# Will this change to a Trainium2 kernel pass its check?

The kernel runs 3 model parts in a row (persimmon, moonl, qwen317) on the 8 cores of one Trainium2 chip. It is written with Tile and Bass and kept as a source tree under src/, which a build step joins into one file. The check builds it, runs it in the instruction-level simulator with the race detector on, and compares the outputs with a reference. The source before the change passes.

## The change

~~~diff
--- a/src/common/attend.py
+++ b/src/common/attend.py
@@ -3,7 +3,7 @@
 from src.common.order import Ring, Slot, hold
 Op, Act = mybir.AluOpType, mybir.ActivationFunctionType
 AX = mybir.AxisListType
-FIRST_FILLER = 5
+FIRST_FILLER = 8
 def place(mem, prefix, at, phases):
     for i in range(2):
         mem.place(f"{prefix}probs{i}", (128, 768), BF16, at + 1536 * i, phases)
--- a/src/ending.py
+++ b/src/ending.py
@@ -20,35 +20,34 @@
                 x.stack_rows(m.recv5[:, :WIDTH], out[112:128, :WIDTH])
             x.scatter(getattr(m, f"recv{t}")[:, :WIDTH], out[:, :WIDTH])
     with job.section():
-        normed = middle.norm_rows(job, middle.sum_rows(job, 2, sum_banks))
+        normed = middle.norm_rows(job, middle.sum_rows(job, 1, sum_banks))
         for i, fill in enumerate(left):
             fill(m.banks[i % 4])()
-        gate_up.blocks(0, range(2))
-        own = middle.flip(job, 2, normed, m.banks[4:6])
+        keep(job, m.banks[7], 4)
+        gate_up.blocks(0, range(1))
+        own = middle.flip(job, 1, normed, m.banks[4:6])
         middle.split_tokens(job, normed)
-    x.gather(m.group2[:], own[:])
+    x.gather(m.group1[:], own[:])
     with job.section():
-        gated = gate_up.blocks(0, range(2, HIDDEN_BLOCKS))
+        gate_up.blocks(0, range(1, 3))
+        summed = middle.sum_rows(job, 2, m.ring(4, 5, 6, 7))
+        gated = gate_up.blocks(0, range(3, HIDDEN_BLOCKS))
         job.result([m.group0], [gated])
         gate_up.blocks(1, range(2))
-        summed = middle.sum_rows(job, 3, m.ring(4, 5, 6, 7))
+        normed = middle.norm_rows(job, middle.root(job, summed))
         gated = gate_up.blocks(1, range(2, HIDDEN_BLOCKS))
         job.result([m.group1], [gated])
-        gate_up.blocks(2, range(2))
-        normed = middle.norm_rows(job, middle.root(job, summed))
-        gated = gate_up.blocks(2, range(2, HIDDEN_BLOCKS))
-        job.result([m.group2], [gated])
-        own = middle.flip(job, 3, normed, m.banks[4:6])
+        own = middle.flip(job, 2, normed, m.banks[4:6])
         enter.selections(job)
         prepare.tables(job)
-    x.gather(m.group3[:], own[:])
+    x.gather(m.group2[:], own[:])
     x.stack_rows(m.splits[:].rearrange("p j n -> p (j n)"), m.split_rows[16:32].rearrange("p j n -> p (j n)"))
     down(4, 0, 1)
     with job.section():
-        arrived = gate_up.blocks(3, range(1))
+        arrived = gate_up.blocks(2, range(1))
         qwen317_plan.load_weights(job, [arrived])
-        gated = gate_up.blocks(3, range(1, HIDDEN_BLOCKS))
-        job.result([m.group3], [gated])
+        gated = gate_up.blocks(2, range(1, HIDDEN_BLOCKS))
+        job.result([m.group2], [gated])
         copies = enter.pick(job, m.recv5, m.splits, banks)
         qwen317_plan.load_values(job, [gated])
     down(2)
@@ -71,7 +70,7 @@
     with job.tc.If(job.rank < 1):
         x.store(job.outs[1], pages, tiles)
     with job.section():
-        mixed = attend.values(job, m.banks[7], flip_bank)
+        mixed = attend.values(job, m.banks[7])
         tail.rows_out(job, 2, banks, slice(0, 1))
         finish.product(job, mixed, m.banks[5])
     x.gather(m.partials3[:], m.y3[:].rearrange("p (k c) -> p k c", k=1))
--- a/src/moonl/config.py
+++ b/src/moonl/config.py
@@ -4,7 +4,7 @@
 HIDDEN_BLOCKS = 4
 HALVES = ((0, 1, 2), (3, 4))
 ORDER = (0, 1, 4, 3, 2)
-GROUPS = ((0,), (1,), (4,), (3, 2))
+GROUPS = ((0, 1), (4,), (3, 2))
 HIDDEN_PLACES = {0: 0, 1: 1, 3: 2, 2: 3, 4: 4}
 EPS = 1e-6
 SCALE = 0.093819419
--- a/src/moonl/middle.py
+++ b/src/moonl/middle.py
@@ -7,13 +7,8 @@
 from src.moonl import enter
 from src.moonl.config import BLOCKS, EPS, WIDTH
 Op, Act = mybir.AluOpType, mybir.ActivationFunctionType
-PIECES = (
-    ((0, (0,), slice(0, 16)),),
-    ((0, (0, 1), slice(0, 32)),),
-    ((1, (1,), slice(0, 32)),),
-    ((1, (0,), slice(0, 16)), (0, (2,), slice(32, 48))),
-)
-FLIPPED = ((16, slice(None)), (32, slice(1, 2)), (32, slice(1, 2)), (48, slice(0, 3, 2)))
+PIECES = (((0, (0, 1), slice(0, 32)),), ((1, (1,), slice(0, 32)),), ((1, (0,), slice(0, 16)), (0, (2,), slice(32, 48))))
+FLIPPED = ((32, slice(None)), (32, slice(1, 2)), (48, slice(0, 3, 2)))
 def sum_rows(job, group, banks):
     m, summed = job.mem, []
     for half, tiles, part in PIECES[group]:
@@ -24,7 +19,7 @@
         places = [(j, r[:, :WIDTH]) for j, r in zip(tiles, received)]
         marks, read = fold(job, places, part.stop, range(WIDTH // 512), banks, x, res, None, part.start)
         job.result(received, [read])
-        if group == 3:
+        if group == 2:
             measured = enter.mean_square(job, part, res, marks)
         else:
             measured = enter.measure(job, part, res, marks, m.middle_normed)
@@ -38,10 +33,7 @@
     return [(part, res, measured) for part, res, _ in summed]
 def norm_rows(job, summed):
     job.touch(*(res for _, res, _ in summed))
-    marks = [enter.scale(job, part, res, measured, job.mem.middle_normed) for part, res, measured in summed]
-    if summed[0][1] is job.mem.res20:
-        job.tail_marks[0] = [*job.tail_marks[0], *marks]
-    return marks
+    return [enter.scale(job, part, res, measured, job.mem.middle_normed) for part, res, measured in summed]
 def flip(job, group, normed, banks):
     m, (rows, keep) = job.mem, FLIPPED[group]
     out = getattr(m, f"owngroup{group}")
--- a/src/moonl/plan.py
+++ b/src/moonl/plan.py
@@ -16,8 +16,9 @@
     put = mem.place
     put("tokens0", (128, 8, 12, 48), BF16, 24576, (5, 7))
     put("tokens1", (128, 8, 12, 32), BF16, 33792, (5, 7))
-    for g in range(4):
-        put(f"group{g}", (128, 8, 12, 32 if g == 3 else 16), BF16, 24576 + 3072 * g, (8, 9))
+    put("group0", (128, 8, 12, 32), BF16, 24576, (8, 9))
+    put("group1", (128, 8, 12, 16), BF16, 30720, (8, 9))
+    put("group2", (128, 8, 12, 32), BF16, 33792, (8, 9))
     put("latent0", (128, 8, 4, 48), BF16, 39936, (5, 7))
     put("latent1", (128, 8, 4, 32), BF16, 43008, (5, 7))
     put("v2", (128, 5, 256), BF16, 45056, (7, 8))
@@ -38,8 +39,9 @@
     put("ownlat0", (128, 4, 48), BF16, 194688, (5, 7))
     put("own1", (128, 12, 32), BF16, 195072, (5, 7))
     put("ownlat1", (128, 4, 32), BF16, 195840, (5, 7))
-    for g in range(4):
-        put(f"owngroup{g}", (128, 12, 32 if g == 3 else 16), BF16, 193536 + 384 * g, (8, 10))
+    put("owngroup0", (128, 12, 32), BF16, 193536, (8, 10))
+    put("owngroup1", (128, 12, 16), BF16, 194304, (8, 10))
+    put("owngroup2", (128, 12, 32), BF16, 194688, (8, 10))
     put("entry_normed", (48, 1536), BF16, 156672, (6, 7))
     put("middle_normed", (48, 1536), BF16, 130048, (8, 9))
     put("lat32", (48, 128), F32, 104448, (5, 7))
--- a/src/moonl/program.py
+++ b/src/moonl/program.py
@@ -8,22 +8,15 @@
             _, rows, copies = finish(steps)
             job.result([rows], copies)
         x.scatter(getattr(m, f"recv{t}")[:, :WIDTH], rows[:, :WIDTH])
-    tile(ORDER[0])
-    tile(ORDER[1])
+    for t in ORDER[:3]:
+        tile(t)
     with job.section():
         advance(steps, 1)
-        summed = middle.sum_rows(job, 0, m.ring(0, 4))
-    tile(ORDER[2])
-    with job.section():
-        own = middle.flip(job, 0, middle.norm_rows(job, summed), [m.banks[5], m.banks[2]])
-    x.gather(m.group0[:], own[:])
-    with job.section():
-        advance(steps, 1)
-        summed = middle.sum_rows(job, 1, m.ring(0, 4))
+        summed = middle.sum_rows(job, 0, m.ring(0, 2))
     tile(ORDER[3])
     with job.section():
-        own = middle.flip(job, 1, middle.norm_rows(job, summed), [m.banks[5], m.banks[2]])
-    x.gather(m.group1[:], own[:])
+        own = middle.flip(job, 0, middle.norm_rows(job, summed), m.banks[4:6])
+    x.gather(m.group0[:], own[:])
     tile(ORDER[4])
     assert next(steps, None) is None
 
--- a/src/moonl/tail.py
+++ b/src/moonl/tail.py
@@ -1,7 +1,6 @@
 from src.common.fold import fold
-from src.moonl.config import WIDTH
-PIECES = (((0, (0, 1), slice(0, 32)),), ((1, (1,), slice(0, 32)),), ((1, (0,), slice(0, 16)), (0, (2,), slice(32, 48))))
-TILES = ((0, 1), (4,), (3, 2))
+from src.moonl.config import GROUPS, WIDTH
+from src.moonl.middle import PIECES
 def rows_out(job, group, banks, which=slice(None)):
     m = job.mem
     for half, tiles, part in PIECES[group][which]:
@@ -12,7 +11,7 @@
         marks, read = fold(job, places, part.stop, range(WIDTH // 512), banks, res, out, None, part.start)
         job.result([out, *received], [*marks, read])
 def pages(job, groups):
-    m, tiles = job.mem, [(g, t) for g in groups for t in TILES[g]]
+    m, tiles = job.mem, [(g, t) for g in groups for t in GROUPS[g]]
     rows = [getattr(m, f"yrows{g}{t // 3}")[16 * (t % 3) : 16 * (t % 3) + 16, :] for g, t in tiles]
     return [t for _, t in tiles], [(getattr(m, f"leaf{t}"), r) for (_, t), r in zip(tiles, rows)]
 
--- a/src/qwen317/attend.py
+++ b/src/qwen317/attend.py
@@ -41,32 +41,29 @@
     return new
 def flip_weights(job, flip_bank, softened):
     m, pe, dve, V = job.mem, job.pe, job.dve, job.V
-    job.touch(m.p3, m.spread_p, m.table16, flip_bank.pair)
-    hold(pe, softened, flip_bank.free)
+    job.touch(m.p3, m.pT3, m.new3, m.stats3, m.table16, flip_bank.pair)
+    hold(dve, softened, job.inverse3)
+    s = lambda i: m.stats3[:, i : i + 1]
+    divided = V.tick(dve.tensor_scalar(m.p3[:], m.p3[:], s(12), None, Op.mult))
+    job.new3_ready = V.tick(dve.tensor_scalar(m.new3[:], job.ident[:ROWS, :ROWS], s(10), s(12), Op.mult, Op.mult))
+    hold(pe, divided, flip_bank.free)
     for j in range(PAST_BLOCKS):
         piece = flip_bank.b16[:, ROWS * j : ROWS * j + ROWS]
         last = pe.transpose(piece, m.p3[:, 128 * j : 128 * j + 128], job.ident[:ROWS, :ROWS])
-    flipped = job.P.tick(last)
-    hold(dve, flipped, job.cleared)
-    for j in range(PAST_BLOCKS):
-        flip_bank.free = V.tick(spread(job, m.spread_p[:, j], flip_bank.b16[:, ROWS * j : ROWS * j + ROWS]))
-def values(job, bank, flip_bank):
-    m, pe, dve, V = job.mem, job.pe, job.dve, job.V
-    job.touch(m.spread_p, m.vcache, m.mix3, m.mixr3, m.spread_o, m.v3, m.stats3, m.table16, bank.pair, flip_bank.pair)
-    hold(pe, flip_bank.free, bank.free, *job.vcache_marks)
-    out = bank.f32[:ROWS, :HEAD]
+    hold(dve, job.P.tick(last))
+    flip_bank.free = job.pT3_ready = V.tick(dve.tensor_copy(m.pT3[:], flip_bank.b16[:, : ROWS * PAST_BLOCKS]))
+def values(job, bank):
+    m, pe = job.mem, job.pe
+    job.touch(m.pT3, m.new3, m.vcache, m.v3, m.spread_o, bank.pair)
+    hold(pe, job.pT3_ready, job.new3_ready, bank.free, *job.vcache_marks)
+    out = bank.f32[:HEAD, :ROWS]
+    pe.matmul(out, m.v3[:], m.new3[:], start=True, stop=False)
     for b in range(SEQUENCES):
         for j in range(PAST_BLOCKS):
-            at = b * PAST_BLOCKS + j
-            last = pe.matmul(out, m.spread_p[:, j, b, :], m.vcache[:, b, j, :], start=at == 0, stop=at == 63)
-    full = job.P.tick(last)
-    hold(dve, full, job.inverse3)
-    bank.free = V.tick(dve.scalar_tensor_tensor(m.mix3[:], m.v3[:], m.stats3[:, 10:11], out, Op.mult, Op.add))
-    hold(dve, bank.free)
-    ready = V.tick(dve.tensor_scalar(m.mixr3[:], m.mix3[:], m.stats3[:, 12:13], None, Op.mult))
-    hold(pe, ready, flip_bank.free)
-    flipped = job.P.tick(pe.transpose(flip_bank.b16[:, :ROWS], m.mixr3[:], job.ident[:ROWS, :ROWS]))
-    hold(dve, flipped, job.output_cleared)
-    flip_bank.free = V.tick(finish.spread(job, flip_bank.b16[:, :ROWS]))
-    return flip_bank.free
+            at = ROWS * j + GROUP * b
+            ends = b == SEQUENCES - 1 and j == PAST_BLOCKS - 1
+            last = pe.matmul(out[:, GROUP * b : GROUP * b + GROUP], m.vcache[:, b, j, :], m.pT3[:, at : at + GROUP], start=False, stop=ends)
+    hold(job.dve, job.P.tick(last), job.output_cleared)
+    bank.free = job.V.tick(finish.spread(job, out))
+    return bank.free
 
--- a/src/qwen317/plan.py
+++ b/src/qwen317/plan.py
@@ -14,7 +14,8 @@
     put("spread_o", (128, 2, 8, 128), BF16, 106496, (11, 11))
     put("vcache", (128, 16, 4, 128), BF16, 73728, (10, 11))
     put("spread_q", (128, 16, 32), BF16, 98304, (10, 11))
-    put("spread_p", (128, 4, 16, 32), BF16, 99328, (10, 11))
+    put("pT3", (128, 128), BF16, 99328, (11, 11))
+    put("new3", (32, 32), BF16, 99584, (11, 11))
     put("gain3", (32, 2, 128), BF16, 206432, (8, 11))
     put("angles3", (32, 2, 64), BF16, 206944, (8, 11))
     put("turn3", (32, 2, 2, 128), F32, 207200, (8, 11))
@@ -29,15 +30,13 @@
     put("y2", (128, 256), BF16, 177664, (11, 11))
     put("h3T", (128, 16, 32), BF16, 131072, (11, 11))
     put("qk3", (32, 2, 128), F32, 132096, (11, 11))
-    put("v3", (32, 128), F32, 133120, (11, 11))
+    put("v3", (32, 128), BF16, 133120, (11, 11))
     put("turned3", (32, 2, 128), F32, 133632, (11, 11))
     put("crossed3", (32, 2, 128), F32, 134656, (11, 11))
     put("junk3", (32, 128), F32, 135680, (11, 11))
     put("qkr3", (32, 2, 128), BF16, 136192, (11, 11))
     put("stats3", (32, 16), F32, 136704, (11, 11))
     put("p3", (32, 512), BF16, 136768, (11, 11))
-    put("mix3", (32, 128), F32, 137792, (11, 11))
-    put("mixr3", (32, 128), BF16, 138304, (11, 11))
 def load_keys(job, after):
     m = job.mem
     job.touch(m.kcache)
--- a/src/qwen317/prepare.py
+++ b/src/qwen317/prepare.py
@@ -35,9 +35,7 @@
             pool.tensor_scalar(a, a, scale, None, Op.mult)
             job.turn3_ready = G.tick(pool.tensor_scalar(b, b, sign, None, Op.mult))
 def clear(job, after):
-    m, pool = job.mem, job.pool
-    job.touch(m.spread_q, m.spread_p)
-    hold(pool, *after)
-    pool.memset(m.spread_q[:], 0.0)
-    job.cleared = job.G.tick(pool.memset(m.spread_p[:], 0.0))
+    job.touch(job.mem.spread_q)
+    hold(job.pool, *after)
+    job.cleared = job.G.tick(job.pool.memset(job.mem.spread_q[:], 0.0))
 
--- a/src/schedule.py
+++ b/src/schedule.py
@@ -12,7 +12,7 @@
     m = job.mem
     buffers = [m.gathered0, m.gathered1, m.gathered2, m.tokens0, m.tokens1, m.latent0, m.latent1, m.partials3]
     buffers += m.numbered("recv", range(6)) + m.numbered("page", range(6)) + m.numbered("leaf", range(5))
-    buffers += m.numbered("group", range(4)) + [m.splits]
+    buffers += m.numbered("group", range(3)) + [m.splits]
     def begun(mark):
         persimmon_plan.load_down_rest(job, [mark])
         moonl_plan.load_projections(job, [mark])
@@ -21,7 +21,7 @@
         moonl_plan.load_attention(job, [mark])
     with job.tc.manual_schedule():
         opened = persimmon_program.opening(job, VECTORS)
-        with job.exchange.block([t[:] for t in buffers], sends=40):
+        with job.exchange.block([t[:] for t in buffers], sends=39):
             persimmon_program.attention_and_up(job, *opened, begun, raised)
             units, steps = handover.down_and_entry(job)
             units.fillers = ending.fillers(job)
~~~

## Review

The change merges row groups, drops one gather, places the new tiles pT3 and new3 in the old spread_p bytes and rewrites the qwen317 value product. In src/qwen317/attend.py, the home of flip_weights and values, which waits and shapes do the old functions use, and what does softened stand for there?

~~~text
$ cat -n src/qwen317/attend.py | sed -n '1,71p'
1	import concourse.bass as bass
2	from concourse import mybir
3	from src.common.order import hold
4	from src.qwen317 import finish
5	from src.qwen317.config import GROUP, HEAD, PAST, PAST_BLOCKS, ROWS, SEQUENCES
6	Op, Act, AX = mybir.AluOpType, mybir.ActivationFunctionType, mybir.AxisListType
7	def spread(job, dst, src):
8	    flat = dst.rearrange("p b c -> p (b c)")
9	    places = bass.AP(tensor=flat.tensor, offset=flat.offset, ap=[flat.ap[0], [34, SEQUENCES], [1, GROUP]])
10	    return job.dve.tensor_copy(places, src.rearrange("p (b g) -> p b g", g=GROUP))
11	def scores(job, bank, flip_bank):
12	    m, pe, dve = job.mem, job.pe, job.dve
13	    job.touch(m.qkr3, m.spread_q, m.kcache, m.junk3, m.stats3, m.table16, bank.pair, flip_bank.pair)
14	    hold(pe, job.qk3_ready, flip_bank.free)
15	    flipped = job.P.tick(pe.transpose(flip_bank.b16[:, :ROWS], m.qkr3[:, 0, :], job.ident[:ROWS, :ROWS]))
16	    hold(dve, flipped, job.cleared)
17	    flip_bank.free = job.V.tick(spread(job, m.spread_q[:], flip_bank.b16[:, :ROWS]))
18	    hold(dve, job.qk3_ready)
19	    product = job.V.tick(dve.tensor_tensor(m.junk3[:], m.qkr3[:, 0, :], m.qkr3[:, 1, :], Op.mult))
20	    hold(dve, product)
21	    job.new_score = job.V.tick(dve.tensor_reduce(m.stats3[:, 6:7], m.junk3[:], AX.X, Op.add))
22	    hold(pe, flip_bank.free, bank.free, *job.key_marks)
23	    for b in range(SEQUENCES):
24	        last = pe.matmul(bank.f32[:ROWS, :], m.spread_q[:, b, :], m.kcache[:, b, :], start=b == 0, stop=b == SEQUENCES - 1)
25	    return job.P.tick(last)
26	def soften(job, bank, scored):
27	    m, act, dve, V = job.mem, job.act, job.dve, job.V
28	    s = lambda i: m.stats3[:, i : i + 1]
29	    job.touch(m.p3, m.stats3)
30	    hold(dve, scored, job.new_score)
31	    last = V.tick(dve.tensor_reduce(s(7), bank.f32[:ROWS, :], AX.X, Op.max))
32	    hold(dve, last)
33	    last = V.tick(dve.tensor_scalar(s(8), s(7), s(6), -1.0, Op.max, Op.mult))
34	    hold(act, last)
35	    bank.free = job.A.tick(act.activation(m.p3[:], bank.f32[:ROWS, :], Act.Exp, bias=s(8), accum_out=s(9)))
36	    new = job.A.tick(act.activation(s(10), s(6), Act.Exp, bias=s(8)))
37	    hold(dve, new)
38	    last = V.tick(dve.tensor_tensor(s(11), s(9), s(10), Op.add))
39	    hold(dve, last)
40	    job.inverse3 = V.tick(dve.reciprocal(s(12), s(11)))
41	    return new
42	def flip_weights(job, flip_bank, softened):
43	    m, pe, dve, V = job.mem, job.pe, job.dve, job.V
44	    job.touch(m.p3, m.spread_p, m.table16, flip_bank.pair)
45	    hold(pe, softened, flip_bank.free)
46	    for j in range(PAST_BLOCKS):
47	        piece = flip_bank.b16[:, ROWS * j : ROWS * j + ROWS]
48	        last = pe.transpose(piece, m.p3[:, 128 * j : 128 * j + 128], job.ident[:ROWS, :ROWS])
49	    flipped = job.P.tick(last)
50	    hold(dve, flipped, job.cleared)
51	    for j in range(PAST_BLOCKS):
52	        flip_bank.free = V.tick(spread(job, m.spread_p[:, j], flip_bank.b16[:, ROWS * j : ROWS * j + ROWS]))
53	def values(job, bank, flip_bank):
54	    m, pe, dve, V = job.mem, job.pe, job.dve, job.V
55	    job.touch(m.spread_p, m.vcache, m.mix3, m.mixr3, m.spread_o, m.v3, m.stats3, m.table16, bank.pair, flip_bank.pair)
56	    hold(pe, flip_bank.free, bank.free, *job.vcache_marks)
57	    out = bank.f32[:ROWS, :HEAD]
58	    for b in range(SEQUENCES):
59	        for j in range(PAST_BLOCKS):
60	            at = b * PAST_BLOCKS + j
61	            last = pe.matmul(out, m.spread_p[:, j, b, :], m.vcache[:, b, j, :], start=at == 0, stop=at == 63)
62	    full = job.P.tick(last)
63	    hold(dve, full, job.inverse3)
64	    bank.free = V.tick(dve.scalar_tensor_tensor(m.mix3[:], m.v3[:], m.stats3[:, 10:11], out, Op.mult, Op.add))
65	    hold(dve, bank.free)
66	    ready = V.tick(dve.tensor_scalar(m.mixr3[:], m.mix3[:], m.stats3[:, 12:13], None, Op.mult))
67	    hold(pe, ready, flip_bank.free)
68	    flipped = job.P.tick(pe.transpose(flip_bank.b16[:, :ROWS], m.mixr3[:], job.ident[:ROWS, :ROWS]))
69	    hold(dve, flipped, job.output_cleared)
70	    flip_bank.free = V.tick(finish.spread(job, flip_bank.b16[:, :ROWS]))
71	    return flip_bank.free
~~~

In src/moonl/plan.py the change re-places the group and owngroup tiles. Which tiles lie next to them, and in which phases?

~~~text
$ cat -n src/moonl/plan.py | sed -n '1,80p'
1	import concourse.bass as bass
2	import numpy as np
3	from src.common import attend
4	from src.common.arena import BF16, F32
5	EIGHT, FOUR = ("core_a", "core_b", "hbm"), ("core_a", "core_b")
6	SHARDS = {
7	    "moonl_w_q": (None, FOUR),
8	    "moonl_w_lift": (None, FOUR),
9	    "moonl_w_o": (FOUR, None),
10	    "moonl_w_gate": (None, EIGHT),
11	    "moonl_w_up": (None, EIGHT),
12	    "moonl_w_down": (EIGHT, None),
13	}
14	VECTORS = [f"moonl_{n}" for n in ("g_a", "g_c", "g_m")]
15	def place(mem):
16	    put = mem.place
17	    put("tokens0", (128, 8, 12, 48), BF16, 24576, (5, 7))
18	    put("tokens1", (128, 8, 12, 32), BF16, 33792, (5, 7))
19	    for g in range(4):
20	        put(f"group{g}", (128, 8, 12, 32 if g == 3 else 16), BF16, 24576 + 3072 * g, (8, 9))
21	    put("latent0", (128, 8, 4, 48), BF16, 39936, (5, 7))
22	    put("latent1", (128, 8, 4, 32), BF16, 43008, (5, 7))
23	    put("v2", (128, 5, 256), BF16, 45056, (7, 8))
24	    put("krT", (128, 5, 128), BF16, 47616, (7, 8))
25	    put("wq2", (128, 12, 384), BF16, 49152, (4, 7))
26	    put("wkv", (128, 12, 448), BF16, 58368, (4, 7))
27	    put("wlift", (128, 3, 512), BF16, 69120, (4, 7))
28	    put("wgu", (128, 12, 1024), BF16, 73728, (5, 9))
29	    put("wo2", (128, 2, 1536), BF16, 98304, (5, 8))
30	    put("wdn2", (128, 4, 1536), BF16, 139264, (8, 10))
31	    put("qnT", (128, 2, 5, 128), BF16, 151552, (7, 8))
32	    put("knT", (128, 2, 5, 128), BF16, 154112, (7, 8))
33	    put("hid2T", (128, 4, 5, 128), BF16, 151552, (9, 10))
34	    put("res20", (48, 1536), F32, 156672, (8, 11))
35	    put("res21", (32, 1536), F32, 164864, (8, 11))
36	    attend.place(mem, "m_", 173056, (8, 8))
37	    put("own0", (128, 12, 48), BF16, 193536, (5, 7))
38	    put("ownlat0", (128, 4, 48), BF16, 194688, (5, 7))
39	    put("own1", (128, 12, 32), BF16, 195072, (5, 7))
40	    put("ownlat1", (128, 4, 32), BF16, 195840, (5, 7))
41	    for g in range(4):
42	        put(f"owngroup{g}", (128, 12, 32 if g == 3 else 16), BF16, 193536 + 384 * g, (8, 10))
43	    put("entry_normed", (48, 1536), BF16, 156672, (6, 7))
44	    put("middle_normed", (48, 1536), BF16, 130048, (8, 9))
45	    put("lat32", (48, 128), F32, 104448, (5, 7))
46	    put("latn", (48, 512), BF16, 104960, (5, 7))
47	    put("room3", (128, 8), F32, 210816, (5, 11))
48	    put("own_angles", (48, 2, 2, 32), BF16, 210848, (1, 7))
49	    put("angles2", (128, 2, 5, 32), BF16, 211104, (1, 7))
50	    put("odd_flag", (128, 1), F32, 211744, (0, 8))
51	    put("qrz", (128, 2, 5, 128), BF16, 122880, (7, 8))
52	    put("wide_angles", (128, 2, 5, 128), BF16, 176896, (5, 7))
53	    put("latp", (128, 3, 5, 128), BF16, 173056, (7, 7))
54	    put("qt", (128, 384), F32, 135424, (7, 7))
55	    put("qx", (128, 384), F32, 136960, (7, 7))
56	    put("qraw", (128, 384), BF16, 138496, (7, 7))
57	    for name, rows, at in (("00", 32, 103424), ("11", 32, 46080), ("21", 16, 173056), ("20", 48, 178176)):
58	        put(f"yrows{name}", (rows, 1536), BF16, at, (10, 11))
59	    put("split_rows", (32, 2, 1536), BF16, 173056, (9, 9))
60	    put("splits", (128, 2, 1536), BF16, 39936, (9, 11))
61	    for t in range(5):
62	        put(f"leaf{t}", (128, 1536), BF16, {0: 24576, 1: 27648, 4: 30720, 2: 139264, 3: 142336}[t], (10, 11) if t in (0, 1, 4) else (11, 11))
63	    for i in range(2):
64	        put(f"turn2_{i}", (128, 5, 128), F32, 125440 + 2560 * i, (7, 7))
65	        put(f"silu{i}", (128, 384), F32, 162816 + 8192 * i, (9, 10))
66	def load_projections(job, after):
67	    m, ins, load = job.mem, job.ins, job.stream.load
68	    job.touch(m.wq2, m.wkv, m.wlift, m.angles2, m.own_angles, m.odd_flag)
69	    odd = job.rank % 2
70	    by_block = lambda name: ins[f"moonl_{name}"].rearrange("(k p) c -> p k c", p=128)
71	    job.wkv_mark = load(m.wkv[:], by_block("w_kv"), after)
72	    job.wq2_marks = []
73	    for h in range(2):
74	        for first, width, at in ((0, 128, 128 * h), (128, 64, 256 + 64 * h)):
75	            src = by_block("w_q")[:, :, bass.ds(odd * 192 + (192 * h + first), width)]
76	            job.wq2_marks.append(load(m.wq2[:, :, at : at + width], src, after))
77	    job.wlift_mark = load(m.wlift[:], by_block("w_lift")[:, :, bass.ds(odd * 256, 512)], after)
78	    job.angle2_marks = []
79	    for j, n in enumerate(("cos", "sin")):
80	        src = ins[f"moonl_{n}"]
~~~

In src/moonl/middle.py, what do sum_rows, norm_rows, flip and split_tokens do with the group index, and which marks do they wait for?

~~~text
$ cat -n src/moonl/middle.py | sed -n '1,62p'
1	from concourse import mybir
2	from src.common.flip import flip_rows
3	from src.common.fold import fold
4	from src.common.norms import inverse_root
5	from src.common.order import hold
6	from src.common.tables import all_columns
7	from src.moonl import enter
8	from src.moonl.config import BLOCKS, EPS, WIDTH
9	Op, Act = mybir.AluOpType, mybir.ActivationFunctionType
10	PIECES = (
11	    ((0, (0,), slice(0, 16)),),
12	    ((0, (0, 1), slice(0, 32)),),
13	    ((1, (1,), slice(0, 32)),),
14	    ((1, (0,), slice(0, 16)), (0, (2,), slice(32, 48))),
15	)
16	FLIPPED = ((16, slice(None)), (32, slice(1, 2)), (32, slice(1, 2)), (48, slice(0, 3, 2)))
17	def sum_rows(job, group, banks):
18	    m, summed = job.mem, []
19	    for half, tiles, part in PIECES[group]:
20	        x, res = getattr(m, f"rows{half}"), getattr(m, f"res2{half}")
21	        received = [getattr(m, f"recv{3 * half + j}") for j in tiles]
22	        job.touch(x, res)
23	        hold(job.dve, *job.tail_marks[half])
24	        places = [(j, r[:, :WIDTH]) for j, r in zip(tiles, received)]
25	        marks, read = fold(job, places, part.stop, range(WIDTH // 512), banks, x, res, None, part.start)
26	        job.result(received, [read])
27	        if group == 3:
28	            measured = enter.mean_square(job, part, res, marks)
29	        else:
30	            measured = enter.measure(job, part, res, marks, m.middle_normed)
31	        summed.append((part, res, measured))
32	    return summed
33	def root(job, summed):
34	    both = job.mem.room3[:48, :]
35	    job.touch(job.mem.room3)
36	    job.act.preload_act_table_set("natural_log_exp_and_others")
37	    measured = inverse_root(job, both[:, 1:2], both[:, 0:1], 1.0, EPS, summed[-1][2])
38	    return [(part, res, measured) for part, res, _ in summed]
39	def norm_rows(job, summed):
40	    job.touch(*(res for _, res, _ in summed))
41	    marks = [enter.scale(job, part, res, measured, job.mem.middle_normed) for part, res, measured in summed]
42	    if summed[0][1] is job.mem.res20:
43	        job.tail_marks[0] = [*job.tail_marks[0], *marks]
44	    return marks
45	def flip(job, group, normed, banks):
46	    m, (rows, keep) = job.mem, FLIPPED[group]
47	    out = getattr(m, f"owngroup{group}")
48	    job.touch(m.middle_normed, m.vec_cols)
49	    block = lambda k: m.middle_normed[:rows, 128 * k : 128 * k + 128]
50	    gain = all_columns(job, "moonl_g_m", BLOCKS)
51	    marks, job.normed2_read = flip_rows(job, block, rows, BLOCKS, banks, out, gain, None, normed, keep)
52	    job.result([out], marks)
53	    return out
54	def split_tokens(job, summed):
55	    m, act, dve = job.mem, job.act, job.dve
56	    job.touch(m.res21)
57	    hold(act, *summed)
58	    high = job.A.tick(act.activation(m.split_rows[:, 0, :], m.res21[:], Act.Copy))
59	    hold(dve, high)
60	    low = job.V.tick(dve.tensor_tensor(m.split_rows[:, 1, :], m.res21[:], m.split_rows[:, 0, :], Op.subtract))
61	    job.tail_marks[1] = [*job.tail_marks[1], low]
62	    job.result([m.split_rows], [low])
~~~

src/schedule.py calls src/handover.py in the diff. What are steps and units, and which order do they impose?

~~~text
$ cat -n src/handover.py | sed -n '1,80p'
1	from src.common.attend import advance
2	from src.moonl import attention, enter, project
3	from src.moonl import plan as moonl_plan
4	from src.moonl.config import HALVES, ORDER, WIDTH, rows
5	from src.persimmon import mlp, tail
6	from src.qwen317 import plan as qwen317_plan
7	def norm_entry(job, half):
8	    m = job.mem
9	    job.tail_marks[half] = tail.rows_out(job, HALVES[half], m.ring(6, 7))[-1:]
10	    own = getattr(m, f"rows{half}")[:, :WIDTH]
11	    return enter.norm(job, slice(0, rows(half)), own, job.tail_marks[half], m.entry_normed)
12	def first_half(job, banks):
13	    m, x = job.mem, job.exchange
14	    for t in range(5):
15	        out = job.send_rows()
16	        with job.section():
17	            if t == 3:
18	                project.widen_angles(job)
19	                attention.silence_copy(job)
20	            wait = job.up_ready, *job.wdn_marks
21	            if t == 4:
22	                copies, _ = mlp.down(job, t, out, banks, wait, range(2))
23	                normed = norm_entry(job, 0)
24	                copies += mlp.down(job, t, out, banks, wait, range(2, 4))[0]
25	            else:
26	                copies, _ = mlp.down(job, t, out, banks, wait)
27	            job.result([out], copies)
28	        x.scatter(getattr(m, f"recv{t}")[:], out[:])
29	    with job.section():
30	        own, flipped = enter.flip(job, 0, m.entry_normed, normed, "moonl_g_a", m.banks[4:6])
31	    x.gather(m.tokens0[:], own[:])
32	    return own, flipped
33	def second_half(job, banks, own, flipped):
34	    m, x, out = job.mem, job.exchange, job.send_rows()
35	    projection = project.Projection(job)
36	    with job.section():
37	        ready = enter.latent(job, 0, own, flipped, m.banks[6])
38	        first, _ = mlp.down(job, 5, out, banks, (), range(2))
39	        lat = enter.flip_latent(job, 0, ready, m.banks[7])
40	        job.touch(out)
41	    x.gather(m.latent0[:], lat[:])
42	    with job.section():
43	        normed = norm_entry(job, 1)
44	        rest, lowered = mlp.down(job, 5, out, banks, (), range(2, 4))
45	        job.result([out], [*first, *rest])
46	        own, flipped = enter.flip(job, 1, m.entry_normed, normed, "moonl_g_a", m.banks[4:6])
47	    x.gather(m.tokens1[:], own[:])
48	    x.scatter(m.recv5[:], out[:])
49	    with job.section():
50	        project.turn_tables(job, m.banks[4], [lowered])
51	        projection.arrange(0)
52	        ready = enter.latent(job, 1, own, flipped, m.banks[6])
53	        asked = projection.queries(0)
54	        job.result([m.tokens0], [asked])
55	        lat = enter.flip_latent(job, 1, ready, m.banks[7])
56	    x.gather(m.latent1[:], lat[:])
57	    return projection
58	def down_and_entry(job):
59	    m, x, banks = job.mem, job.exchange, job.mem.ring(0, 1, 2, 3)
60	    job.tail_marks, job.normed2_read, job.latn_read = [None, None], None, None
61	    projection = second_half(job, banks, *first_half(job, banks))
62	    units = attention.begin(job, projection.marks)
63	    steps = units.tiles(ORDER, job.send_rows)
64	    with job.section():
65	        projection.keys_values(0)
66	        advance(steps, 2)
67	        tail.rows_out(job, (5,), m.ring(4, 5, 7))
68	    pages = tail.pages(job)
69	    x.to_first(pages)
70	    with job.section():
71	        advance(steps, 2)
72	        projection.banks, projection.swap_banks = m.ring(0, 1, 7), m.ring(4)
73	        projection.arrange(1)
74	        asked = projection.queries(1)
75	        job.result([m.tokens1], [asked])
76	        full = projection.keys_values(1)
77	        qwen317_plan.load_small(job, [asked])
78	        qwen317_plan.load_keys(job, [full])
79	        qwen317_plan.load_output(job, [full])
80	    with job.tc.If(job.rank < 1):
~~~

src/handover.py imports advance from src/common/attend.py. How does FIRST_FILLER decide when fillers are drawn, and what happens when they run out?

~~~text
$ cat -n src/common/attend.py | sed -n '1,80p'
1	from concourse import mybir
2	from src.common.arena import BF16, F32
3	from src.common.order import Ring, Slot, hold
4	Op, Act = mybir.AluOpType, mybir.ActivationFunctionType
5	AX = mybir.AxisListType
6	FIRST_FILLER = 5
7	def place(mem, prefix, at, phases):
8	    for i in range(2):
9	        mem.place(f"{prefix}probs{i}", (128, 768), BF16, at + 1536 * i, phases)
10	        mem.place(f"{prefix}probsT{i}", (128, 768), BF16, at + 3072 + 1536 * i, phases)
11	        mem.place(f"{prefix}mixT{i}", (128, 256), BF16, at + 6144 + 512 * i, phases)
12	    mem.place(f"{prefix}soft_room", (128, 8), F32, at + 7168, phases)
13	def advance(steps, n):
14	    for _ in range(n):
15	        assert next(steps) is None
16	def finish(steps):
17	    while (done := next(steps)) is None:
18	        pass
19	    return done
20	class Unit:
21	    def __init__(self, tile, head):
22	        self.tile, self.head, self.keys = tile, head, 128 * (tile + 1)
23	class Attention:
24	    def __init__(self, job, view):
25	        m = job.mem
26	        self.job, self.view = job, view
27	        self.score_banks = Ring([m.banks[0:2], m.banks[2:4]])
28	        self.flip_banks, self.mix_bank = m.ring(4, 5), m.banks[6]
29	        self.out_banks, self.late_banks, self.fill_banks = m.ring(7), m.ring(7, 0, 1, 2, 3), m.ring(1, 3)
30	        pair = lambda name: Ring([Slot(getattr(m, f"{view.prefix}{name}{i}")) for i in range(2)])
31	        self.probs, self.flips, self.mixes = pair("probs"), pair("probsT"), pair("mixT")
32	        self.room = getattr(m, f"{view.prefix}soft_room")
33	        self.rooms = Ring([self.room[:, 2 * i : 2 * i + 2] for i in range(4)])
34	        self.chunks, self.copies, self.fillers = [], [], []
35	    def tiles(self, tiles, send):
36	        units = [Unit(t, h) for t in tiles for h in range(self.view.heads)]
37	        n = len(units)
38	        last, filled = self.view.maximum_last, None
39	        for i in range(-2, n + 1):
40	            copy, filled = filled, None
41	            if self.fillers and i >= FIRST_FILLER:
42	                filled = self.fillers.pop(0)(self.fill_banks.next())
43	            if i + 2 < n:
44	                self.scores(units[i + 2])
45	            if 0 <= i + 1 < n and not last:
46	                self.soften(units[i + 1])
47	            done = [self.output(self.out_banks)] if len(self.chunks) > 1 and self.view.chunks_a_step > 1 else []
48	            if 0 <= i < n:
49	                self.flip(units[i])
50	            if i >= 1:
51	                self.mix(units[i - 1])
52	            if 0 <= i + 1 < n and last:
53	                self.soften(units[i + 1])
54	            if copy:
55	                copy()
56	            if self.chunks:
57	                done.append(self.output(self.out_banks))
58	            if i >= 1 and units[i - 1].head == self.view.heads - 1:
59	                self.collect(units[i - 1], send())
60	            if filled and i == n:
61	                filled()
62	            yield done[-1] if done else None
63	        while self.chunks:
64	            yield self.output(self.late_banks)
65	    def scores(self, u):
66	        job, pe = self.job, self.job.pe
67	        banks = self.score_banks.next()
68	        u.pair, u.banks = banks[0].pair, banks if u.keys > 512 else banks[:1]
69	        job.touch(u.pair, job.mem.table16, *self.view.operands[0])
70	        hold(pe, *(b.free for b in u.banks), *self.view.score_marks(u.tile))
71	        for start in range(0, u.keys, 512):
72	            stop = min(start + 512, u.keys)
73	            terms = self.view.score_terms(u.head, u.tile, slice(start, stop))
74	            for j, (q, k) in enumerate(terms):
75	                ends = stop < u.keys and j == len(terms) - 1
76	                pe.matmul(u.pair[:, start:stop], q, k, start=j == 0, stop=ends)
77	        u.scored = job.P.tick(pe.matmul(u.pair[:, u.keys - 128 : u.keys], job.ident, job.causal, start=False, stop=True))
78	    def soften(self, u):
79	        job = self.job
80	        u.probs, room = self.probs.next(), self.rooms.next()
~~~

src/qwen317/attend.py shows that values had DVE read v3, where the change has PE read it. Open hazards: the v3 wait, res20 after the dropped tail mark, banks 0, 2, 4 and 5, bytes under pT3 and the group tiles, filler order. Who writes v3, and with what mark?

~~~text
$ cat -n src/qwen317/project.py | sed -n '1,35p'
1	from concourse import mybir
2	from src.common.norms import inverse_root
3	from src.common.order import hold
4	from src.qwen317.config import BLOCKS, EPS, HEAD, ROWS
5	Op, Act = mybir.AluOpType, mybir.ActivationFunctionType
6	def project(job, bank):
7	    m, pe, act, dve, V = job.mem, job.pe, job.act, job.dve, job.V
8	    job.touch(m.h3T, m.wqkv3, m.qk3, m.v3, m.turned3, m.crossed3, m.junk3, m.qkr3, m.stats3, m.turn3, bank.pair)
9	    hold(pe, job.h3_ready, bank.free, *job.wqkv3_marks)
10	    out = bank.f32[:ROWS, :]
11	    for k in range(BLOCKS):
12	        last = pe.matmul(out, m.h3T[:, k, :], m.wqkv3[:, k, :], start=k == 0, stop=k == BLOCKS - 1)
13	    full = job.P.tick(last)
14	    q, k = m.qk3[:, 0, :], m.qk3[:, 1, :]
15	    hold(dve, full, job.pick3_ready)
16	    first = V.tick(dve.tensor_scalar(q, out[:, :HEAD], m.stats3[:, 13:14], None, Op.mult))
17	    dve.tensor_scalar(k, out[:, 256:384], m.stats3[:, 1:2], None, Op.mult)
18	    dve.tensor_scalar(m.v3[:], out[:, 384:], m.stats3[:, 1:2], None, Op.mult)
19	    hold(dve, first)
20	    bank.free = V.tick(dve.scalar_tensor_tensor(q, out[:, HEAD:256], m.stats3[:, 14:15], q, Op.mult, Op.add))
21	    hold(act, bank.free)
22	    for j, x in enumerate((q, k)):
23	        squared = job.A.tick(act.activation(m.junk3[:], x, Act.Square, accum_out=m.stats3[:, 2 + j : 3 + j]))
24	        hold(act, squared)
25	    scaled = inverse_root(job, m.stats3[:, 4:6], m.stats3[:, 2:4], 1.0 / HEAD, EPS, squared)
26	    hold(dve, bank.free, job.turn3_ready)
27	    dve.tensor_tensor(m.turned3[:], m.qk3[:], m.turn3[:, 0], Op.mult)
28	    dve.tensor_tensor(m.crossed3[:, :, :64], m.qk3[:, :, 64:], m.turn3[:, 1, :, :64], Op.mult)
29	    last = V.tick(dve.tensor_tensor(m.crossed3[:, :, 64:], m.qk3[:, :, :64], m.turn3[:, 1, :, 64:], Op.mult))
30	    hold(dve, last)
31	    last = V.tick(dve.tensor_tensor(m.turned3[:], m.turned3[:], m.crossed3[:], Op.add))
32	    hold(dve, last, scaled)
33	    spread = m.stats3[:, 4:6].unsqueeze(2).broadcast_to([ROWS, 2, HEAD])
34	    job.qk3_ready = V.tick(dve.tensor_tensor(m.qkr3[:], m.turned3[:], spread, Op.mult))
35	    return full
~~~

src/moonl/middle.py shows that sum_rows goes through fold with tail_marks. In src/common/fold.py, which rows are written and read, and what does fold wait for?

~~~text
$ cat -n src/common/fold.py | sed -n '1,26p'
1	from concourse import mybir
2	from src.common.order import hold
3	from src.common.tables import adder
4	Op, Act = mybir.AluOpType, mybir.ActivationFunctionType
5	def fold(job, received, rows, chunks, banks, base, out, bias=None, first_row=0, by_act=None):
6	    pe, dve, marks, part = job.pe, job.dve, [], slice(first_row, rows)
7	    job.touch(job.mem.table16)
8	    for n in chunks:
9	        bank, cut = banks.next(), slice(512 * n, 512 * n + 512)
10	        job.touch(bank.pair)
11	        hold(pe, bank.free)
12	        if bias:
13	            pe.matmul(bank.f32[:rows, :], bias[0][:, :rows], bias[1][:, cut], start=True, stop=False)
14	        if by_act:
15	            pe.matmul(bank.f32[:rows, :], by_act[0], by_act[1][:, cut], start=not bias, stop=False)
16	        for at, (j, tile) in enumerate(received):
17	            first, ends = not (bias or by_act) and at == 0, at == len(received) - 1
18	            last = pe.matmul(bank.f32[:rows, :], adder(job, j, rows), tile[:, cut], start=first, stop=ends)
19	        full = job.P.tick(last)
20	        hold(job.act if by_act else dve, full)
21	        if by_act:
22	            bank.free = job.A.tick(job.act.activation(out[part, cut], bank.f32[part, :], Act.Copy))
23	        else:
24	            bank.free = job.V.tick(dve.tensor_tensor(out[part, cut], bank.f32[part, :], base[part, cut], Op.add))
25	        marks.append(bank.free)
26	    return marks, full
~~~

src/common/attend.py up to line 80 shows which banks scores take and that fillers are drawn from FIRST_FILLER on. In the rest, which bank.free marks are set, and does any reader of banks 0 to 5 lack one?

~~~text
$ cat -n src/common/attend.py | sed -n '78,141p'
78	    def soften(self, u):
79	        job = self.job
80	        u.probs, room = self.probs.next(), self.rooms.next()
81	        top, u.total = room[:, 0:1], room[:, 1:2]
82	        job.touch(u.pair, self.room, u.probs.t)
83	        u.p, s = u.probs.t[:, : u.keys], u.pair[:, : u.keys]
84	        hold(job.dve, u.scored)
85	        maxed = job.V.tick(job.dve.tensor_reduce(top, s, AX.X, Op.max, negate=True))
86	        hold(job.act, maxed, u.probs.free)
87	        u.exped = job.A.tick(job.act.activation(u.p, s, Act.Exp, bias=top, accum_out=u.total))
88	        for bank in u.banks:
89	            bank.free = u.exped
90	    def flip(self, u):
91	        job, dve, pe = self.job, self.job.dve, self.job.pe
92	        hold(dve, u.exped)
93	        inverted = job.V.tick(dve.reciprocal(u.total, u.total))
94	        hold(dve, inverted)
95	        ready = job.V.tick(dve.tensor_scalar(u.p, u.p, u.total, None, Op.mult))
96	        u.bank = self.flip_banks.next()
97	        job.touch(u.bank.pair, self.room, u.probs.t, job.mem.table16)
98	        hold(pe, ready, u.bank.free)
99	        for k in range(u.tile + 1):
100	            cut = slice(128 * k, 128 * k + 128)
101	            last = pe.transpose(u.bank.b16[:, cut], u.p[:, cut], job.ident)
102	        u.probs.free = u.turned = job.P.tick(last)
103	    def mix(self, u):
104	        job, pe, view = self.job, self.job.pe, self.view
105	        u.flips = self.flips.next()
106	        job.touch(u.flips.t, self.mix_bank.pair, u.bank.pair, *view.operands[1])
107	        hold(job.dve, u.turned, u.flips.free)
108	        u.bank.free = job.V.tick(job.dve.tensor_copy(u.flips.t[:, : u.keys], u.bank.b16[:, : u.keys]))
109	        hold(pe, u.bank.free, *view.value_marks(u.tile))
110	        if u.head == 0:
111	            hold(pe, self.mix_bank.free)
112	        rows, cols = view.mix_place(u.head)
113	        for k in range(u.tile + 1):
114	            flipped = u.flips.t[:, 128 * k : 128 * k + 128]
115	            last = pe.matmul(self.mix_bank.f32[rows, cols], view.values(u.head, k), flipped, start=k == 0, stop=k == u.tile)
116	        u.flips.free = u.mixed = job.P.tick(last)
117	    def collect(self, u, out):
118	        job, slot = self.job, self.mixes.next()
119	        job.touch(slot.t, self.mix_bank.pair)
120	        hold(job.act, u.mixed, slot.free)
121	        self.mix_bank.free = job.A.tick(job.act.activation(slot.t[:], self.mix_bank.f32[:, :256], Act.Copy))
122	        self.chunks = [(u.tile, slot, self.mix_bank.free, out, n) for n in range(self.view.chunks)]
123	    def output(self, banks):
124	        job, pe, view = self.job, self.job.pe, self.view
125	        tile, slot, mixed, out, n = self.chunks.pop(0)
126	        bank, cut = banks.next(), slice(512 * n, 512 * n + 512)
127	        job.touch(bank.pair, slot.t, out, *view.operands[2])
128	        hold(pe, mixed, bank.free, *view.out_marks)
129	        for k in range(2):
130	            last = pe.matmul(bank.f32, slot.t[:, 128 * k : 128 * k + 128], view.out_weights(k, cut), start=k == 0, stop=k == 1)
131	        slot.free = self.read = job.P.tick(last)
132	        if (banks is self.late_banks or view.dve_copies) and n % 2:
133	            hold(job.dve, slot.free)
134	            bank.free = job.V.tick(job.dve.tensor_copy(out[:, cut], bank.f32))
135	        else:
136	            hold(job.act, slot.free)
137	            bank.free = job.A.tick(job.act.activation(out[:, cut], bank.f32, Act.Copy))
138	        self.copies.append(bank.free)
139	        if n == view.chunks - 1:
140	            copies, self.copies = self.copies, []
141	            return tile, out, copies
~~~

The change rewrites the step loop in src/moonl/program.py. What stands in that file around it?

~~~text
$ cat -n src/moonl/program.py | sed -n '1,28p'
1	from src.common.attend import advance, finish
2	from src.moonl import middle
3	from src.moonl.config import ORDER, WIDTH
4	def attention_and_middle(job, steps):
5	    m, x = job.mem, job.exchange
6	    def tile(t):
7	        with job.section():
8	            _, rows, copies = finish(steps)
9	            job.result([rows], copies)
10	        x.scatter(getattr(m, f"recv{t}")[:, :WIDTH], rows[:, :WIDTH])
11	    tile(ORDER[0])
12	    tile(ORDER[1])
13	    with job.section():
14	        advance(steps, 1)
15	        summed = middle.sum_rows(job, 0, m.ring(0, 4))
16	    tile(ORDER[2])
17	    with job.section():
18	        own = middle.flip(job, 0, middle.norm_rows(job, summed), [m.banks[5], m.banks[2]])
19	    x.gather(m.group0[:], own[:])
20	    with job.section():
21	        advance(steps, 1)
22	        summed = middle.sum_rows(job, 1, m.ring(0, 4))
23	    tile(ORDER[3])
24	    with job.section():
25	        own = middle.flip(job, 1, middle.norm_rows(job, summed), [m.banks[5], m.banks[2]])
26	    x.gather(m.group1[:], own[:])
27	    tile(ORDER[4])
28	    assert next(steps, None) is None
~~~

src/moonl/program.py and src/common/attend.py show that a score bank is freed at soften and a flip bank at mix, so a step in flight decides banks 0, 2, 4 and 5. Which heads and chunks_a_step does src/moonl/attention.py set?

~~~text
$ cat -n src/moonl/attention.py | sed -n '1,36p'
1	from concourse import mybir
2	from src.common.attend import Attention
3	from src.common.order import hold
4	from src.moonl.config import HEADS, VALUE
5	class View:
6	    prefix, heads, chunks, chunks_a_step = "m_", HEADS, 3, 2
7	    dve_copies = maximum_last = True
8	    def __init__(self, job, marks):
9	        self.job, self.mem, self.marks = job, job.mem, marks
10	        m = job.mem
11	        self.operands = [m.qnT, m.knT, m.qrz, m.krT], [m.v2], [m.wo2]
12	        self.out_marks = (job.wo2_ready,)
13	    def score_marks(self, tile):
14	        upto = slice(0, tile + 1)
15	        return [self.marks["qn"][tile], self.marks["qr"][tile], self.job.qr_cleared, *self.marks["kn"][upto], *self.marks["kr"][upto]]
16	    def score_terms(self, head, tile, keys):
17	        m = self.mem
18	        flat = lambda t: t.rearrange("p t i -> p (t i)")
19	        plain = (m.qnT[:, head, tile, :], flat(m.knT[:, head])[:, keys])
20	        return [plain, (m.qrz[:, head, tile, :], flat(m.krT[:])[:, keys])]
21	    def value_marks(self, tile):
22	        return self.marks["v"][: tile + 1]
23	    def values(self, head, block):
24	        return self.mem.v2[:, block, VALUE * head : VALUE * head + VALUE]
25	    def mix_place(self, head):
26	        return slice(0, 128), slice(128 * head, 128 * head + 128)
27	    def out_weights(self, block, cut):
28	        return self.mem.wo2[:, block, cut]
29	def silence_copy(job):
30	    m = job.mem
31	    job.touch(m.wo2, m.odd_flag)
32	    hold(job.pool, job.wo2_mark, job.flag_mark)
33	    rows = m.wo2[:, 0, :]
34	    job.wo2_ready = job.G.tick(job.pool.tensor_scalar(rows, rows, m.odd_flag[:], None, mybir.AluOpType.mult))
35	def begin(job, marks):
36	    return Attention(job, View(job, marks))
~~~

src/handover.py takes four steps, so indices -2 to 1 are spent and the first finish ends at 4. The new values starts one accumulation on 32 columns and adds to 2-column parts, with a stop on the last part. Which pages in docs/ state what start and stop do to PSUM?

~~~text
$ grep -rnE 'start=|stop=|accumulat' docs
(library or docs, not printed)
~~~

The hazard left over on PSUM is whether the simulator accepts a read of columns whose own last product had no stop. What do the docs say that skip_group_check skips?

~~~text
$ grep -rnE 'skip_group_check|group check|same group|stop=False' docs/trainium-docs
(library or docs, not printed)
~~~

Per the docs grep, the group check allows one open group per bank and quadrant and closes it at stop. The new values opens one group over its 32 columns, adds inside it and stops once, so it likely satisfies that. Rounding of v3 and p3 and the lines of src/schedule.py outside the diff stay unread or unmeasured. Does the changed kernel pass?

## Verdict

1. The change merges tiles 0 and 1 into one group and rebuilds the value product.
2. Banks: program.py sums after attention step 9. Scores ended at step 7 and softening at step 8, so banks 0 and 2 carry valid marks (attend.py 43-53, 88). Step 9 leaves a flip in bank 5; step 10 mixes it (108) before flip takes 4 and 5. Fillers from step 8 use banks 1, 3, 1; the last copies at once (60).
3. res20: the dropped mark guarded the second fold, over rows 0-31, which rewrote rows 0-15. The last fold writes rows 32-47 (fold.py 24), so nothing needs it; middle_normed is ordered by the PE fold behind flip.
4. Bytes: groups 0 and 1 end at 30720 and 33792, matching leaves 0 and 1 and leaf 4. pT3 ends at 99584 and new3 at 99648, below yrows00 at 103424; Over wo2, the write of pT3 waits for the PE transposes of flip_weights; that of new3 comes before them, but waits for softened and inverse3, which follow the PE scores.
5. v3: DVE writes it (project.py 18) before later DVE ticks that PE awaits through pT3_ready. p3 waits for softened and inverse3.
6. PSUM: one group starts on 32 columns, adds in pairs, stops once; the documented check allows it.
7. One gather fewer fits 39 sends.
8. The risk that weighs most is bank reuse around steps 9 and 10; it comes out ordered. Extra bfloat16 rounding of p3 and v3 is open, likely within tolerance.

Forecast: passes.

## The check

~~~text
tile_stack_persimmon_moonl_qwen317.py: 43 modules, 2279 lines
Relative error of output 0 in the simulator: 3.856e-03
Relative error of output 1 in the simulator: 5.331e-03
Relative error of output 2 in the simulator: 5.068e-03
1 passed
~~~

## What the pass rests on

The check passed, with output 1 at 5.331e-03, so the forecast held. The bank choice of the merged fold in src/moonl/program.py is one thing the pass rests on: bank 5 holds the last unit's transposes after step 9. What does the check report when the fold takes bank 5 instead of bank 2?

After step 9, bank 5 holds the transposed weights of the last unit of tile 2, and its free mark still dates from the mix of unit 7 in step 8. The choice of banks 0 and 2 keeps the fold off them. With bank 5, the PE passes the stale mark and writes float32 sums over rows 0 to 31 of the transposes. The DVE copy in step 10 comes after the fold on PE and DVE, so the race detector likely stays silent, and copies halves of float32 sums as bfloat16 weights.

~~~diff
--- a/src/moonl/program.py
+++ b/src/moonl/program.py
@@ -12,7 +12,7 @@
         tile(t)
     with job.section():
         advance(steps, 1)
-        summed = middle.sum_rows(job, 0, m.ring(0, 2))
+        summed = middle.sum_rows(job, 0, m.ring(0, 5))
     tile(ORDER[3])
     with job.section():
         own = middle.flip(job, 0, middle.norm_rows(job, summed), m.banks[4:6])
~~~

The build should succeed, and likely no race is reported. Output 1 should be wrong in tile 2, with a large relative error or with NaN or inf from the misread halves; the likely outcome is wrong values.

~~~text
tile_stack_persimmon_moonl_qwen317.py: 43 modules, 2279 lines
E   concourse.bass_interp.WorkerFailure: Worker process crashed during simulation: 2 (exit code 1), 3 (exit code 1), 4 (exit code 1), 6 (exit code 1), 8 (exit code 1)
E   Worker 2 raised bass_rust.NonfiniteError: pair2 has 1 nonfinite elements, 0.002034505208333333%
E   caused by RuntimeError: in instruction I-5574: OpDebugInfo(OpDebugInfoData { op_name: None, tensorizer_id: None, filename: Some("tile_stack_persimmon_moonl_qwen317.py"), lineno: Some(1105), bass_funcname: Some("common_attend__Attention.mix"), kernel_name: Some("test_tile_stack_persimmon_moonl_qwen317:timed_kernel"), 
E   (The other workers' errors are in this exception's `raised`, and on stderr.)
1 failed
~~~

## Why

In src/moonl/program.py the changed kernel folds group 0 after attention step 9, when bank 5 still holds the transposed weights of unit 9. Its free mark, set by the mix of unit 7 in step 8, does not cover them; the mix in step 10 copies them out. The fold on banks 0 and 2 passed. With bank 5 in place of bank 2, worker 2 raised a NonfiniteError for pair2 in Attention.mix. This isolates the bank choice, not the change's other parts.

The try's forecast leaned to wrong values in output 1; the run stopped at a nonfinite element in mix.

In src/moonl/program.py, folds between attention steps held on banks without pending transposes, and the fold failed with a bank whose free mark predated the transposes in it.

Read before the verdict: src/qwen317/attend.py:1-71, src/moonl/plan.py:1-80, src/moonl/middle.py:1-62, src/handover.py:1-80, src/common/attend.py:1-80, src/qwen317/project.py:1-35, src/common/fold.py:1-26, src/common/attend.py:78-141, src/moonl/program.py:1-28, src/moonl/attention.py:1-36.
